# Will this change to a Trainium2 kernel pass its check?

The kernel runs 3 model parts in a row (whispe, codegen350, persimmon) on the 8 cores of one Trainium2 chip. It is written with Tile and Bass and kept as a source tree under src/, which a build step joins into one file. The check builds it, runs it in the instruction-level simulator with the race detector on, and compares the outputs with a reference. The source before the change passes.

## The change

~~~diff
--- a/src/codegen350/config.py
+++ b/src/codegen350/config.py
@@ -4,7 +4,7 @@
 CHUNKS = 8
 ROUND = {1: 3, 0: 4}
 HEADS = Attention(keys=512, causal=True, piece0={3: 18, 4: 22}, score_banks=(2, 3), mix_bank=7, halves=True)
-LOADS = "wq wk wv wo wu0 wu1 wd0 wd1".split()
+LOADS = "wq wk wv wo wu0 wu1 wu2 wu3 wd0 wd1 wd2 wd3".split()
 Q0 = 9
 AUG0 = 12
 def load(name):
--- a/src/codegen350/ffn.py
+++ b/src/codegen350/ffn.py
@@ -5,8 +5,8 @@
 def up(K, b, m):
     i, mem = ROUND[b], K.mem
     if i == 3 and m == 0:
-        K.pe.wait_ge(*landed(K, load("wu0")))
-        K.pe.wait_ge(*landed(K, load("wu1")))
+        for j in range(4):
+            K.pe.wait_ge(*landed(K, load(f"wu{j}")))
     ffn.up(K, i, m, mem.wu2, CHUNKS, lambda c: quadnorm.gathered(K, b, c))
 def gelu(K, b, pair):
     for t in (2 * pair, 2 * pair + 1):
@@ -19,7 +19,7 @@
     i = ROUND[b]
     K.pe.wait_ge(K.sem.ge, 4 * i + 4)
     if i == 3:
-        for name in ("wo", "wd0", "wd1"):
+        for name in ("wo", "wd0", "wd1", "wd2", "wd3"):
             K.pe.wait_ge(*landed(K, load(name)))
     for T in range(2):
         ffn.down(K, i, 0, T, terms(K, b)[0], stop=False)
--- a/src/codegen350/loads.py
+++ b/src/codegen350/loads.py
@@ -5,7 +5,7 @@
     return [
         *[(chunked(t[:]), by_chunk(w(n))) for t, n in ((m.wq2, "w_q"), (m.wk2, "w_k"), (m.wv2, "w_v"))],
         (m.wo2[:], w("w_o")[:, :]),
-        *[(chunked(m.wu2[:])[:, j : j + 2], wu[:, j : j + 2]) for j in (0, 2)],
-        *[(m.wd2[:, k : k + 2], wd[:, k : k + 2]) for k in (0, 2)],
+        *[(chunked(m.wu2[:])[:, j], wu[:, j]) for j in range(4)],
+        *[(m.wd2[:, k], wd[:, k]) for k in range(4)],
     ]
 
--- a/src/persimmon/config.py
+++ b/src/persimmon/config.py
@@ -3,8 +3,7 @@
 NAME = "persimmon_"
 CHUNKS, TILES, PIECES = 16, 8, 4
 BLOCK = 5
-LOADS = [*(f"wu{i}" for i in range(8)), *(f"wd{i}" for i in range(8)), "bd"]
-GROUPS_OF_WU = 2
+LOADS = [*(f"wu{c}" for c in range(16)), *(f"wd{k}{n}" for k in range(8) for n in range(2)), "bd"]
 def load(name):
     return len(FIRST) + len(SECOND) + LOADS.index(name)
 
--- a/src/persimmon/ffn.py
+++ b/src/persimmon/ffn.py
@@ -9,8 +9,7 @@
 def up(K, m):
     def rhs(c):
         if m == 0:
-            if c % 2 == 0:
-                K.pe.wait_ge(*landed(K, load(f"wu{c // 2}")))
+            K.pe.wait_ge(*landed(K, load(f"wu{c}")))
             wait_chunk(K, c)
         return K.mem.h3[:, c, :]
     ffn.up(K, BLOCK, m, K.mem.wu3, CHUNKS, rhs)
@@ -30,7 +29,8 @@
     if (n, T) == (0, 0):
         K.pe.wait_ge(K.sem.sq, 8)
         for k in range(8):
-            K.pe.wait_ge(*landed(K, load(f"wd{k}")))
+            for half in range(2):
+                K.pe.wait_ge(*landed(K, load(f"wd{k}{half}")))
     ffn.down(K, BLOCK, n, T, terms(K)[:4], stop=False)
 def terms(K):
     return [(hid(K)[:, k, :], K.mem.wd3[:, k, :]) for k in range(8)]
--- a/src/persimmon/loads.py
+++ b/src/persimmon/loads.py
@@ -3,10 +3,9 @@
     S, m, w = K.sem, K.mem, lambda n: K.ins["persimmon_" + n]
     wu = w("w_up").rearrange("(f j p u) n -> p (f j) u n", f=2, j=4, u=2)
     wd = w("w_down").rearrange("(k p) n -> p k n", p=128)
-    up = m.wu3[:].rearrange("p (g u) n -> p g u n", u=2)
     return [
-        *[(up[:, g], wu[:, g]) for g in range(8)],
-        *[(m.wd3[:, k], wd[:, k], (S.q, 9) if k < 6 else (S.zp, 3)) for k in range(8)],
+        *[(m.wu3[:, c], wu[:, c // 2, c % 2]) for c in range(16)],
+        *[(m.wd3[:, k, cols], wd[:, k, cols], (S.q, 9) if k < 6 else (S.zp, 3)) for k in range(8) for cols in (slice(0, 1024), slice(1024, 2048))],
         (m.bd3[:], row(w("b_down")), (S.up, 12)),
     ]
 
--- a/src/schedule.py
+++ b/src/schedule.py
@@ -111,8 +111,10 @@
         quadnorm.combine(K, 2 + b)
         norm2.finish(K, b - 1)
         pieces1(K, b)
+        if b == 1:
+            deal1(K, b)
         quadnorm.turn(K, 2 + b, b - 1)
-        deal1(K, b)
+    deal1(K, 2)
     out1.send(K, 0)
     out1.send(K, 1)
 def pieces1(K, b):
@@ -181,10 +183,10 @@
         if m % 2:
             ffn3.relu(K, m - 1)
             ffn3.relu(K, m)
-        if m == 5:
-            for f in (3, 4):
+        if m in (1, 5):
+            for f in (0, 1, 2) if m == 1 else (3, 4):
                 K.dve.wait_ge(K.sem.r_y[f], SHARED)
-            K.dve.nop().then_inc(K.sem.got1, 1)
+            K.dve.nop().then_inc(K.sem.got0 if m == 1 else K.sem.got1, 1)
         if m == 2:
             out2.add(K, 0)
             out2.send(K, 0)
@@ -199,9 +201,6 @@
     out3.send(K, 3)
 def finish(K):
     S = K.sem
-    for f in range(3):
-        K.sp.wait_ge(S.r_y[f], SHARED)
-    K.sp.nop().then_inc(S.got0, 1)
     K.pool.wait_ge(S.sent, 23 * SENT)
     K.pool.wait_ge(S.sent_p0, 6 * SENT)
     K.pool.wait_ge(S.sent_p1, 4 * SENT)
@@ -215,8 +214,8 @@
 def weights(K):
     stream.stream(K, 0, loads1.first_loads(K))
     stream.stream(K, first.load("wo0"), loads1.loads(K))
-    stream.stream(K, second.load("wq"), loads2.loads(K), depth=4)
-    stream.stream(K, third.load("wu0"), loads3.loads(K), depth=4)
+    stream.stream(K, second.load("wq"), loads2.loads(K), depth=2)
+    stream.stream(K, third.load("wu0"), loads3.loads(K), depth=2)
 def layers(K):
     S, m = K.sem, K.mem
     prelude(K)
~~~

## Review

The change splits weight loads, lowers the stream depth from 4 to 2, moves deal1 and moves the got0 wait. The question here is where deal1 stands in src/schedule.py, from line 80 on.

~~~text
$ cat -n src/schedule.py | sed -n '80,159p'
80	                quadnorm.combine(K, 0)
81	                oproj.finish(K, 0)
82	            if b == 2 and k == 3:
83	                quadnorm.turn(K, 0, 0)
84	            if b and k == 4:
85	                oproj.project(K, b - 1)
86	        if b < 2:
87	            attention.maxima_row(K, A, b + 1, b + 1)
88	        attention.values(K, A, b, b, 5)
89	        if b == 0:
90	            exchange.wait_hello(K)
91	        oproj.deal_mix(K, b)
92	    quadnorm.combine(K, 1)
93	def whispe_ffn(K):
94	    oproj.finish(K, 1)
95	    quadnorm.turn(K, 1, 1)
96	    for m in range(4):
97	        ffn1.up(K, 0, m)
98	    oproj.project(K, 2)
99	    ffn1.down_first(K, 0)
100	    quadnorm.combine(K, 2)
101	    oproj.finish(K, 2)
102	    pieces1(K, 0)
103	    deal1(K, 0)
104	    quadnorm.turn(K, 2, 2)
105	    for b in (1, 2):
106	        for m in range(4):
107	            ffn1.up(K, b, m)
108	        out1.add(K, b - 1)
109	        norm2.read(K, b - 1)
110	        ffn1.down_first(K, b)
111	        quadnorm.combine(K, 2 + b)
112	        norm2.finish(K, b - 1)
113	        pieces1(K, b)
114	        quadnorm.turn(K, 2 + b, b - 1)
115	        deal1(K, b)
116	    out1.send(K, 0)
117	    out1.send(K, 1)
118	def pieces1(K, b):
119	    for n, T in ffn1.PIECES:
120	        ffn1.down(K, b, n, T)
121	def deal1(K, b):
122	    for n in range(2):
123	        ffn1.deal(K, b, n)
124	def codegen(K):
125	    A = second.HEADS
126	    for b in range(2):
127	        qkv2.project(K, b)
128	        qkv2.take(K, b)
129	        qkv2.rotate(K, b)
130	        qkv2.turn_values(K, b)
131	    ffn2.up(K, 1, 0)
132	    ffn2.up(K, 1, 1)
133	    ffn2.gelu(K, 1, 0)
134	    out1.add(K, 2)
135	    out1.send(K, 2)
136	    qkv2.wait_heads(K)
137	    attention.score_half(K, A, 3, 1, 0)
138	    ffn2.up(K, 1, 2)
139	    attention.score_half(K, A, 3, 1, 1)
140	    ffn2.up(K, 1, 3)
141	    ffn2.gelu(K, 1, 1)
142	    attention.maxima_row(K, A, 3, 1)
143	    K.act.preload_act_table_set("natural_log_exp_and_others")
144	    for k in range(4):
145	        ffn2.up(K, 0, k)
146	        attention.piece(K, A, 3, 1, k)
147	        if k:
148	            attention.values(K, A, 3, 1, k - 1)
149	    attention.values(K, A, 3, 1, 3)
150	    ffn2.mixed(K, 1)
151	    ffn2.down_first(K, 1)
152	    pieces2(K, 1)
153	    ffn2.wait_pieces(K)
154	    for T in range(2):
155	        attention.score_half(K, A, 4, 0, T)
156	    out2.add(K, 1)
157	    norm3.read(K)
158	    attention.maxima_row(K, A, 4, 0)
159	    attention.piece(K, A, 4, 0, 0)
~~~

Lines 80 to 159 showed deal1, but not yet the other changed lines. This look asks what order the last third of src/schedule.py gives to the r_y waits, the got0 increment and the stream calls.

~~~text
$ cat -n src/schedule.py | sed -n '160,235p'
160	    quadnorm.combine(K, 5)
161	    norm3.finish(K)
162	    attention.piece(K, A, 4, 0, 1)
163	    attention.values(K, A, 4, 0, 0)
164	    attention.values(K, A, 4, 0, 1)
165	    quadnorm.turn(K, 5, 2)
166	    ffn2.mixed(K, 0)
167	    for pair in range(2):
168	        ffn2.gelu(K, 0, pair)
169	    ffn2.down_first(K, 0)
170	    pieces2(K, 0)
171	    out2.send(K, 1)
172	def pieces2(K, b):
173	    for n in range(2):
174	        for T in range(2):
175	            ffn2.down(K, b, n, T)
176	        ffn2.deal(K, b, n)
177	def persimmon(K):
178	    norm3.gain(K)
179	    for m in range(8):
180	        ffn3.up(K, m)
181	        if m % 2:
182	            ffn3.relu(K, m - 1)
183	            ffn3.relu(K, m)
184	        if m == 5:
185	            for f in (3, 4):
186	                K.dve.wait_ge(K.sem.r_y[f], SHARED)
187	            K.dve.nop().then_inc(K.sem.got1, 1)
188	        if m == 2:
189	            out2.add(K, 0)
190	            out2.send(K, 0)
191	    for n in range(4):
192	        for T in range(2):
193	            ffn3.down_first(K, n, T)
194	            if n and T:
195	                out3.add(K, n - 1)
196	                out3.send(K, n - 1)
197	            ffn3.down(K, n, T)
198	    out3.add(K, 3)
199	    out3.send(K, 3)
200	def finish(K):
201	    S = K.sem
202	    for f in range(3):
203	        K.sp.wait_ge(S.r_y[f], SHARED)
204	    K.sp.nop().then_inc(S.got0, 1)
205	    K.pool.wait_ge(S.sent, 23 * SENT)
206	    K.pool.wait_ge(S.sent_p0, 6 * SENT)
207	    K.pool.wait_ge(S.sent_p1, 4 * SENT)
208	    for n in range(3):
209	        K.dve.wait_ge(S.r_z[n], SHARED)
210	    K.dve.nop().then_inc(S.got2, 1)
211	    K.act.wait_ge(S.r_z[3], SHARED)
212	    K.act.nop().then_inc(S.last, 1)
213	    K.pool.nop().then_inc(S.fin, 1)
214	    K.act.nop().then_inc(S.fin, 1)
215	def weights(K):
216	    stream.stream(K, 0, loads1.first_loads(K))
217	    stream.stream(K, first.load("wo0"), loads1.loads(K))
218	    stream.stream(K, second.load("wq"), loads2.loads(K), depth=4)
219	    stream.stream(K, third.load("wu0"), loads3.loads(K), depth=4)
220	def layers(K):
221	    S, m = K.sem, K.mem
222	    prelude(K)
223	    done = {(S.got0, 1): [K.y0[:, :]], (S.got1, 1): [K.y1[:, :]], (S.got2, 1): [K.y2[:, :]], (S.last, 1): [K.y2b[:, :]], (S.fin, 2): [*(t[:] for t in m.placed), m.psum[:]]}
224	    with K.tc.tile_critical(name="layers", done=done):
225	        weights(K)
226	        whispe_heads(K)
227	        whispe_rounds(K)
228	        whispe_ffn(K)
229	        codegen(K)
230	        persimmon(K)
231	        finish(K)
232	    K.sp.dma_start(out=K.outs[0][:, :], in_=K.y0[:, :])
233	    K.sp.dma_start(out=K.outs[1][:, :], in_=K.y1[:, :])
234	    K.sp.dma_start(out=K.outs[2][:, 0:1536], in_=K.y2[:, :])
235	    K.sp.dma_start(out=K.outs[2][:, 1536:2048], in_=K.y2b[:, :])
~~~

The lines of src/schedule.py did not show the stream itself. This look asks which lines of src/ name stream, landed, r_y, got0 or got1, so that each waiter and each increment is listed.

~~~text
$ grep -rnE 'got0|got1|landed|stream\.|r_y|GROUPS_OF_WU' src
src/schedule.py:186:                K.dve.wait_ge(K.sem.r_y[f], SHARED)
src/schedule.py:187:            K.dve.nop().then_inc(K.sem.got1, 1)
src/schedule.py:203:        K.sp.wait_ge(S.r_y[f], SHARED)
src/schedule.py:204:    K.sp.nop().then_inc(S.got0, 1)
src/schedule.py:216:    stream.stream(K, 0, loads1.first_loads(K))
src/schedule.py:217:    stream.stream(K, first.load("wo0"), loads1.loads(K))
src/schedule.py:218:    stream.stream(K, second.load("wq"), loads2.loads(K), depth=4)
src/schedule.py:219:    stream.stream(K, third.load("wu0"), loads3.loads(K), depth=4)
src/schedule.py:223:    done = {(S.got0, 1): [K.y0[:, :]], (S.got1, 1): [K.y1[:, :]], (S.got2, 1): [K.y2[:, :]], (S.last, 1): [K.y2b[:, :]], (S.fin, 2): [*(t[:] for t in m.placed), m.psum[:]]}
src/common/stream.py:12:def landed(K, k):
src/common/fold.py:22:    place_rows(K, dst, K.mem.y[:, f, :], K.sem.r_y[f])
src/common/sems.py:14:    sent sent_p0 sent_p1 got0 got1 got2 last fin
src/common/sems.py:22:    r_y0 r_y1 r_y2 r_y3 r_y4
src/common/sems.py:36:        self.r_y = [getattr(self, f"r_y{f}") for f in range(5)]
src/whispe/norm_in.py:2:from src.common.stream import landed
src/whispe/norm_in.py:7:    K.dve.wait_ge(*landed(K, load(f"x{i}")))
src/whispe/ffn.py:2:from src.common.stream import landed
src/whispe/ffn.py:9:            K.pe.wait_ge(*landed(K, load("wu0")))
src/whispe/ffn.py:10:            K.pe.wait_ge(*landed(K, load("wu1")))
src/whispe/ffn.py:22:        K.pe.wait_ge(*landed(K, load("wd0")))
src/whispe/ffn.py:30:            K.pe.wait_ge(*landed(K, load("wd1")))
src/whispe/qkv.py:2:from src.common.stream import landed
src/whispe/qkv.py:14:        K.pe.wait_ge(*landed(K, load(name)))
src/whispe/qkv.py:20:    K.pe.wait_ge(*landed(K, load("wv")))
src/whispe/oproj.py:5:from src.common.stream import landed
src/whispe/oproj.py:19:            K.dve.wait_ge(*landed(K, load(f"xq{j}")))
src/whispe/oproj.py:25:            K.pe.wait_ge(*landed(K, load(f"wo{s // 2}")))
src/persimmon/config.py:7:GROUPS_OF_WU = 2
src/persimmon/ffn.py:4:from src.common.stream import landed
src/persimmon/ffn.py:13:                K.pe.wait_ge(*landed(K, load(f"wu{c // 2}")))
src/persimmon/ffn.py:33:            K.pe.wait_ge(*landed(K, load(f"wd{k}")))
src/persimmon/out.py:3:from src.common.stream import landed
src/persimmon/out.py:12:        K.pe.wait_ge(*landed(K, load("bd")))
src/codegen350/ffn.py:4:from src.common.stream import landed
src/codegen350/ffn.py:8:        K.pe.wait_ge(*landed(K, load("wu0")))
src/codegen350/ffn.py:9:        K.pe.wait_ge(*landed(K, load("wu1")))
src/codegen350/ffn.py:23:            K.pe.wait_ge(*landed(K, load(name)))
src/codegen350/qkv.py:4:from src.common.stream import landed
src/codegen350/qkv.py:17:        K.pe.wait_ge(*landed(K, load(name)))
~~~

The old got0 sits on SP in finish at schedule.py:202-204, and weights queues all four streams at 216-219 before any layer. The question now is how src/common/stream.py computes landed, which semaphores it rotates over, what depth guards, and on which engine.

~~~text
$ cat -n src/common/stream.py | sed -n '1,60p'
1	from src.common.sems import RING
2	def stream(K, first, loads, depth=RING):
3	    ring = K.sem.ring
4	    for k, (dst, src, *gates) in enumerate(loads, first):
5	        for gate in gates:
6	            K.sp.wait_ge(*gate)
7	        if k >= RING:
8	            K.sp.wait_ge(ring[k % RING], 16 * (k // RING))
9	        if k >= depth and depth < RING:
10	            K.sp.wait_ge(ring[(k - depth) % RING], 16 * ((k - depth) // RING + 1))
11	        K.sp.dma_start(out=dst, in_=src).then_inc(ring[k % RING], 16)
12	def landed(K, k):
13	    return K.sem.ring[k % RING], 16 * (k // RING + 1)
14	def by_chunk(ap):
15	    return ap.rearrange("(j p u) n -> p j u n", j=4, u=2)
16	def chunked(t):
17	    return t.rearrange("p (j u) n -> p j u n", u=2)
~~~

stream.py:4-13 gave it: SP waits gates, then the ring reuse, then the load depth back; landed is ring index k modulo RING with 16 per lap. This look asks where src/ places wu3, wd3, wu2, wd2 and bd3, and who else reads them.

~~~text
$ grep -rnE 'wu3|wd3|wu2|wd2|bd3|wq2|wk2|wv2|wo2' src
src/common/arena.py:17:A3, END_A3 = lay(BASE, ("wd3", [128, 8, 2048], BF))
src/common/arena.py:22:    ("h3", [128, 16, 256], BF), ("relu3", [128, 4, 256], F32), ("bd3", [1, 2048], BF),
src/common/arena.py:26:    ("wq2", [128, 8, 128], BF), ("wk2", [128, 8, 128], BF), ("wv2", [128, 8, 128], BF),
src/common/arena.py:27:    ("wo2", [128, 1024], BF), ("wu2", [128, 8, 512], BF), ("wd2", [128, 4, 1024], BF),
src/common/arena.py:29:D, END_D = lay(END_C, ("wu3", [128, 16, 1024], BF))
src/common/arena.py:50:assert A3["wd3"][2] + 6 * 4096 <= A["wq1"][2]
src/whispe/config.py:5:LOADS = "x0 x1 wq x2 x3 wk wv x4 x5 wo0 wo1 wo2 wo3 xq0 xq1 xq2 xq3 wu0 wu1 wd0 wd1".split()
src/persimmon/ffn.py:16:    ffn.up(K, BLOCK, m, K.mem.wu3, CHUNKS, rhs)
src/persimmon/ffn.py:36:    return [(hid(K)[:, k, :], K.mem.wd3[:, k, :]) for k in range(8)]
src/persimmon/loads.py:6:    up = m.wu3[:].rearrange("p (g u) n -> p g u n", u=2)
src/persimmon/loads.py:9:        *[(m.wd3[:, k], wd[:, k], (S.q, 9) if k < 6 else (S.zp, 3)) for k in range(8)],
src/persimmon/loads.py:10:        (m.bd3[:], row(w("b_down")), (S.up, 12)),
src/persimmon/out.py:16:        K.pe.matmul(out[rows_of(j)], lhsT=m.ones[0:1, 0:32], rhs=m.bd3[0:1, 512 * n + 128 * j : 512 * n + 128 * j + 128], start=True, stop=False)
src/codegen350/ffn.py:10:    ffn.up(K, i, m, mem.wu2, CHUNKS, lambda c: quadnorm.gathered(K, b, c))
src/codegen350/ffn.py:17:    return [(K.mem.hid[:, b, k, :], K.mem.wd2[:, k, :]) for k in range(4)], [(K.mem.mixT[:, ROUND[b], :], K.mem.wo2)]
src/codegen350/loads.py:6:        *[(chunked(t[:]), by_chunk(w(n))) for t, n in ((m.wq2, "w_q"), (m.wk2, "w_k"), (m.wv2, "w_v"))],
src/codegen350/loads.py:7:        (m.wo2[:], w("w_o")[:, :]),
src/codegen350/loads.py:8:        *[(chunked(m.wu2[:])[:, j : j + 2], wu[:, j : j + 2]) for j in (0, 2)],
src/codegen350/loads.py:9:        *[(m.wd2[:, k : k + 2], wd[:, k : k + 2]) for k in (0, 2)],
src/codegen350/qkv.py:16:    for out, w, name in zip(outs, (m.wq2, m.wk2, m.wv2), ("wq", "wk", "wv")):
~~~

The index order of names and loads agrees, and arena.py:17-29 places wd3 in A3 and wu3 in D, with an assertion at line 50 on the first six wd3 rows. This look asks who else lies at those offsets.

~~~text
$ cat -n src/common/arena.py | sed -n '1,75p'
1	from math import prod
2	from concourse import mybir
3	from src.common.kit import BF, F32
4	BASE, TOP = 16512, 229344
5	def lay(at, *rows):
6	    plan = {}
7	    for name, shape, dtype in rows:
8	        plan[name] = (shape, dtype, at)
9	        at += (prod(shape[1:]) * (4 if dtype == F32 else 2) + 31) // 32 * 32
10	    return plan, at
11	A, END_A = lay(
12	    BASE,
13	    ("x", [128, 6, 1024], BF), ("h1", [128, 8, 768], BF),
14	    ("wq1", [128, 8, 128], BF), ("wk1", [128, 8, 128], BF), ("wv1", [128, 8, 128], BF),
15	    ("bv1", [1, 128], BF), ("bo1", [1, 1024], BF),
16	)
17	A3, END_A3 = lay(BASE, ("wd3", [128, 8, 2048], BF))
18	B, END_B = lay(END_A, ("wo1", [128, 8, 1024], BF), ("wu1", [128, 8, 512], BF), ("wd1", [128, 4, 1024], BF))
19	B2, END_B2 = lay(
20	    END_A,
21	    ("turn_q", [128, 2, 256], BF), ("turn_1", [128, 2, 256], F32), ("turn_2", [128, 2, 256], F32), ("turn_v", [128, 256], BF),
22	    ("h3", [128, 16, 256], BF), ("relu3", [128, 4, 256], F32), ("bd3", [1, 2048], BF),
23	)
24	C, END_C = lay(
25	    END_B,
26	    ("wq2", [128, 8, 128], BF), ("wk2", [128, 8, 128], BF), ("wv2", [128, 8, 128], BF),
27	    ("wo2", [128, 1024], BF), ("wu2", [128, 8, 512], BF), ("wd2", [128, 4, 1024], BF),
28	)
29	D, END_D = lay(END_C, ("wu3", [128, 16, 1024], BF))
30	E, END_E = lay(
31	    END_D,
32	    ("ident", [128, 128], BF), ("ones", [128, 128], BF), ("sel", [128, 2, 32], BF),
33	    ("quad", [128, 4, 32], F32), ("mask_qk", [128, 128], BF), ("mask_kq", [128, 128], BF),
34	    ("swap", [128, 128], BF), ("s16", [128, 16], F32), ("s32", [128, 32], F32), ("half", [128, 1], F32),
35	    ("veca", [9, 256], BF), ("vecb", [24, 256], BF), ("cola", [128, 4, 9], F32), ("colb", [128, 4, 24], F32),
36	    ("bd1", [1, 1024], BF), ("bd2", [1, 1024], BF),
37	    ("vecq", [128, 256], BF), ("spread", [128, 128], BF), ("tableq", [128, 4, 256], BF),
38	    ("cos", [128, 512], BF), ("sin", [128, 512], BF), ("rcos", [128, 4, 16], BF), ("rsin", [128, 4, 16], BF),
39	    ("stat1", [128, 6, 2, 6], F32), ("mv1", [128, 6, 2], F32), ("rstd1", [128, 6], F32),
40	    ("qn", [128, 768], BF), ("kn", [128, 768], BF), ("qa", [128, 2, 768], BF), ("ka", [128, 2, 768], BF), ("v", [128, 6, 128], BF),
41	    ("mcol", [128, 2, 4], BF), ("pT", [128, 4, 2, 256], BF), ("lnsum", [128, 256], F32), ("rsum", [128, 256], F32),
42	    ("mixT", [128, 5, 256], BF), ("mixg", [128, 3, 8, 32], BF), ("xq", [128, 3, 256], BF), ("z", [128, 3, 256], F32),
43	    ("stat", [128, 6, 6], F32), ("mv", [128, 6, 2], F32), ("var", [128, 6], F32), ("rstd", [128, 6], F32),
44	    ("cent", [128, 2, 256], F32), ("hq", [128, 2, 256], BF), ("hT", [128, 6, 256], BF),
45	    ("every", [128, 3, 8, 256], BF), ("hid", [128, 2, 4, 256], BF), ("part", [128, 2, 2, 1024], BF), ("pe", [128, 3, 2, 1024], BF),
46	    ("y", [128, 5, 256], BF), ("y3", [128, 4, 128], BF),
47	)
48	E0, _ = lay(E["pe"][2], ("wide", [128, 2, 4, 128], BF))
49	PRELUDE = ("s16", "s32", "veca")
50	assert A3["wd3"][2] + 6 * 4096 <= A["wq1"][2]
51	assert END_A3 <= END_A and END_B2 <= END_B and END_E <= TOP, (END_A3 - END_A, END_B2 - END_B, END_E - TOP)
52	class Arena:
53	    def __init__(self, nc, stack):
54	        stack.enter_context(nc.sbuf_tensor("arena", [128, TOP - BASE], mybir.dt.uint8))
55	        self.psum = stack.enter_context(nc.psum_tensor("banks", [128, 8 * 512], F32))
56	        self.placed = []
57	        for plan in (A, A3, B, B2, C, D, E, E0):
58	            for name, (shape, dtype, at) in plan.items():
59	                t = nc.alloc_sbuf_tensor_at(name, shape, dtype, offset=at)
60	                setattr(self, name, t)
61	                if name not in PRELUDE:
62	                    self.placed.append(t)
63	    def bank(self, i, n=1):
64	        return self.psum[:, 512 * i : 512 * (i + n)]
~~~

arena.py:11-28 put wd3 rows 6 and 7 over wq1 to bo1 and bd3 over wu1, and each split load keeps the gate of its row. Open hazards: moved deal1 counts, got0 wait on DVE, slower loads. This look asks what ffn1.deal and down do.

~~~text
$ cat -n src/whispe/ffn.py | sed -n '1,60p'
1	from src.common import ffn, quadnorm
2	from src.common.stream import landed
3	from src.whispe.config import CHUNKS, load
4	PIECES = ((0, 0), (0, 1), (1, 0), (1, 1))
5	def up(K, b, m):
6	    if m == 0:
7	        K.pe.wait_ge(*quadnorm.arrived(K, b))
8	        if b == 0:
9	            K.pe.wait_ge(*landed(K, load("wu0")))
10	            K.pe.wait_ge(*landed(K, load("wu1")))
11	            K.act.wait_ge(K.sem.colv, 1)
12	    ffn.up(K, b, m, K.mem.wu1, CHUNKS, lambda c: quadnorm.gathered(K, b, c))
13	    if m % 2:
14	        for t in (m - 1, m):
15	            ffn.gelu(K, b, t, K.mem.colb[:, 2 + t % 2, t // 2 : t // 2 + 1], K.mem.hid[:, b % 2, t, :])
16	def terms(K, b):
17	    return [(K.mem.hid[:, b % 2, k, :], K.mem.wd1[:, k, :]) for k in range(4)]
18	def down_first(K, b):
19	    S = K.sem
20	    K.pe.wait_ge(S.ge, 4 * b + 2)
21	    if b == 0:
22	        K.pe.wait_ge(*landed(K, load("wd0")))
23	    for n, T in PIECES:
24	        ffn.down(K, b, n, T, terms(K, b)[:2], stop=False)
25	def down(K, b, n, T):
26	    S, mem = K.sem, K.mem
27	    if (n, T) == (0, 0):
28	        K.pe.wait_ge(S.ge, 4 * b + 4)
29	        if b == 0:
30	            K.pe.wait_ge(*landed(K, load("wd1")))
31	    ffn.down(K, b, n, T, terms(K, b)[2:], start=False)
32	    sent = [(S.sent_p0, 32)] if b == 2 and n == 0 else []
33	    ffn.keep(K, b, n, T, mem.part[:, b % 2, T, 512 * n : 512 * n + 512], sent)
34	def deal(K, b, n):
35	    S, mem, half = K.sem, K.mem, slice(512 * n, 512 * n + 512)
36	    ffn.deal(K, b, n, mem.pe[:, b, :, half], mem.part[:, b % 2, :, half], S.r_p[b][n], (S.sent_p0, S.sent_p1)[b % 2])
~~~

deal1 for b=1 now precedes turn 3. The question is which engines and counters common/ffn.py uses for keep and deal.

~~~text
$ cat -n src/common/ffn.py | sed -n '1,60p'
1	from src.common.exchange import deal_rows
2	from src.common.kit import ACT, halves_first
3	def slot_of(K, t):
4	    return K.mem.bank(t % 4 // 2)[:, 256 * (t % 2) : 256 * (t % 2) + 256]
5	def up(K, i, m, weight, chunks, rhs):
6	    S, t = K.sem, 4 * i + m
7	    if t >= 4 and t % 2 == 0:
8	        K.pe.wait_ge(S.ge, t - 2)
9	    for c in range(chunks):
10	        ins = K.pe.matmul(slot_of(K, t), lhsT=weight[:, c, 128 * m : 128 * m + 128], rhs=rhs(c), start=c == 0, stop=c == chunks - 1)
11	    ins.then_inc(S.up, 1)
12	def gelu(K, i, m, bias, hid):
13	    S, t = K.sem, 4 * i + m
14	    K.act.wait_ge(S.up, t + 2 - t % 2)
15	    if i >= 2 and m == 0:
16	        K.act.wait_ge(S.dn, 4 * (i - 1))
17	    K.act.activation(out=halves_first(hid), in_=slot_of(K, t), func=ACT.Gelu_apprx_tanh, bias=bias).then_inc(S.ge, 1)
18	def down(K, i, n, T, terms, start=True, stop=True):
19	    S, d = K.sem, 4 * i + 2 * n + T
20	    e = d // 2
21	    if e >= 2 and start:
22	        K.pe.wait_ge((S.ea, S.ev)[T], e - 1)
23	    for k, (l, r) in enumerate(terms):
24	        ins = K.pe.matmul(
25	            K.mem.bank(2 + d % 4), lhsT=l[:, 128 * T : 128 * T + 128], rhs=r[:, 512 * n : 512 * n + 512],
26	            start=start and k == 0, stop=stop and k == len(terms) - 1,
27	        )
28	    if stop:
29	        ins.then_inc(S.dn, 1)
30	def keep(K, i, n, T, dst, sent=()):
31	    S, d = K.sem, 4 * i + 2 * n + T
32	    eng = (K.act, K.dve)[T]
33	    for gate in sent:
34	        eng.wait_ge(*gate)
35	    eng.wait_ge(S.dn, d + 1)
36	    (K.act.copy if T == 0 else K.dve.tensor_copy)(out=dst, in_=K.mem.bank(2 + d % 4)).then_inc((S.ea, S.ev)[T], 1)
37	def deal(K, i, n, dst, src, arrival, sent):
38	    S, e = K.sem, 2 * i + n
39	    K.pool.wait_ge(S.ea, e + 1)
40	    K.pool.wait_ge(S.ev, e + 1)
41	    deal_rows(K, dst, src, arrival, sent)
~~~

common/ffn.py:37-41 shows deal as Pool alone, after ea and ev. For the moved got0 wait it matters who writes y and who sends it. This look asks which lines of src/ hold the sends of y, their waits and the semaphores yq, fo, r_p, sent_p0 and sent_p1.

~~~text
$ grep -rnE 'place_rows|fold\.|\.yq|\.fo\b|r_p\b|sent_p|r_z|y0\b|y1\b|y2b?\b|mem\.y\b|m\.y\b' src
src/main.py:20:        K.y0 = nc.dram_tensor("y0_rows", [768, 1024], BF, addr_space="Shared")
src/main.py:21:        K.y1 = nc.dram_tensor("y1_rows", [512, 1024], BF, addr_space="Shared")
src/main.py:22:        K.y2 = nc.dram_tensor("y2_rows", [256, 1536], BF, addr_space="Shared")
src/main.py:23:        K.y2b = nc.dram_tensor("y2_last", [256, 512], BF, addr_space="Shared")
src/schedule.py:206:    K.pool.wait_ge(S.sent_p0, 6 * SENT)
src/schedule.py:207:    K.pool.wait_ge(S.sent_p1, 4 * SENT)
src/schedule.py:209:        K.dve.wait_ge(S.r_z[n], SHARED)
src/schedule.py:211:    K.act.wait_ge(S.r_z[3], SHARED)
src/schedule.py:223:    done = {(S.got0, 1): [K.y0[:, :]], (S.got1, 1): [K.y1[:, :]], (S.got2, 1): [K.y2[:, :]], (S.last, 1): [K.y2b[:, :]], (S.fin, 2): [*(t[:] for t in m.placed), m.psum[:]]}
src/schedule.py:232:    K.sp.dma_start(out=K.outs[0][:, :], in_=K.y0[:, :])
src/schedule.py:233:    K.sp.dma_start(out=K.outs[1][:, :], in_=K.y1[:, :])
src/schedule.py:234:    K.sp.dma_start(out=K.outs[2][:, 0:1536], in_=K.y2[:, :])
src/schedule.py:235:    K.sp.dma_start(out=K.outs[2][:, 1536:2048], in_=K.y2b[:, :])
src/common/fold.py:1:from src.common.exchange import HERE, place_rows
src/common/fold.py:6:        K.pe.wait_ge(S.yq, f)
src/common/fold.py:11:        K.pe.wait_ge(S.r_p[f][n], HERE)
src/common/fold.py:15:    t.then_inc(S.fo, 1)
src/common/fold.py:18:    K.dve.wait_ge(S.fo, f + 1)
src/common/fold.py:19:    K.dve.tensor_tensor(out=m.y[:, f, :], in0=m.bank(6)[:, 0:256], in1=residual, op=ALU.add).then_inc(S.yq, 1)
src/common/fold.py:21:    K.pool.wait_ge(K.sem.yq, f + 1)
src/common/fold.py:22:    place_rows(K, dst, K.mem.y[:, f, :], K.sem.r_y[f])
src/common/exchange.py:15:def place_rows(K, dst, src, arrival):
src/common/sems.py:14:    sent sent_p0 sent_p1 got0 got1 got2 last fin
src/common/sems.py:22:    r_y0 r_y1 r_y2 r_y3 r_y4
src/common/sems.py:23:    r_z0 r_z1 r_z2 r_z3
src/common/sems.py:34:        self.r_p = [[getattr(self, f"r_p{f}{n}") for n in range(2)] for f in range(5)]
src/common/sems.py:37:        self.r_z = [getattr(self, f"r_z{n}") for n in range(4)]
src/whispe/ffn.py:32:    sent = [(S.sent_p0, 32)] if b == 2 and n == 0 else []
src/whispe/ffn.py:36:    ffn.deal(K, b, n, mem.pe[:, b, :, half], mem.part[:, b % 2, :, half], S.r_p[b][n], (S.sent_p0, S.sent_p1)[b % 2])
src/whispe/out.py:4:    fold.fold(K, b, b, K.mem.bd1)
src/whispe/out.py:6:    fold.output_rows(K, b, K.mem.z[:, b, :])
src/whispe/out.py:8:    fold.send_rows(K, b, K.y0[block(b), :])
src/persimmon/norm.py:6:    K.dve.wait_ge(K.sem.yq, ROWS + 1)
src/persimmon/norm.py:7:    quadnorm.read(K, 5, K.mem.y[:, ROWS, :])
src/persimmon/norm.py:10:    quadnorm.finish(K, 5, K.mem.y[:, ROWS, :])
src/persimmon/ffn.py:41:    sent = [(S.sent_p0, 96), (S.sent_p1, 64)] if n == 0 else []
src/persimmon/out.py:1:from src.common.exchange import HERE, place_rows
src/persimmon/out.py:10:        K.pe.wait_ge(S.yq, 5)
src/persimmon/out.py:19:        K.pe.matmul(out[rows_of(j)], lhsT=m.ident[:, rows_of(src)], rhs=m.y[:, ROWS, quarter(j % 2, 128)], start=False, stop=False)
src/persimmon/out.py:29:    dst = K.y2b[:, :] if n == PIECES - 1 else K.y2[:, 512 * n : 512 * n + 512]
(49 lines in all)
~~~

The moved got0 wait depends on the frames that fold sends, since the r_y grep pointed to src/common/fold.py:22. This look asks what fold adds, stores and sends, on which engines and with which waits.

~~~text
$ cat -n src/common/fold.py | sed -n '1,40p'
1	from src.common.exchange import HERE, place_rows
2	from src.common.kit import ALU, quarter, rows_of
3	def fold(K, f, slot, bias):
4	    S, m, out = K.sem, K.mem, K.mem.bank(6)[:, 0:256]
5	    if f:
6	        K.pe.wait_ge(S.yq, f)
7	        K.pe.wait_ge(S.hs, f + 3 if f < 3 else f + 2)
8	    for j in range(4):
9	        K.pe.matmul(out[rows_of(j)], lhsT=m.ones[0:1, 0:32], rhs=bias[0:1, quarter(j)], start=True, stop=False)
10	    for n in range(2):
11	        K.pe.wait_ge(S.r_p[f][n], HERE)
12	        for T in range(2):
13	            for j in (2 * n, 2 * n + 1):
14	                t = K.pe.matmul(out[rows_of(j)], lhsT=m.sel[:, T, :], rhs=m.pe[:, slot, T, quarter(j)], start=False, stop=T == 1)
15	    t.then_inc(S.fo, 1)
16	def output_rows(K, f, residual):
17	    S, m = K.sem, K.mem
18	    K.dve.wait_ge(S.fo, f + 1)
19	    K.dve.tensor_tensor(out=m.y[:, f, :], in0=m.bank(6)[:, 0:256], in1=residual, op=ALU.add).then_inc(S.yq, 1)
20	def send_rows(K, f, dst):
21	    K.pool.wait_ge(K.sem.yq, f + 1)
22	    place_rows(K, dst, K.mem.y[:, f, :], K.sem.r_y[f])
~~~

fold.py:6-22 shows y sends on Pool after yq. For the overlap, the wd3 gates are q at 9 and zp at 3. This look asks which PE reads in src/whispe/qkv.py stand ahead of the increments of q, and who reads bv1 and the h1 chunks.

~~~text
$ cat -n src/whispe/qkv.py | sed -n '1,50p'
1	from src.common.kit import ACT, block, heads
2	from src.common.stream import landed
3	from src.whispe.config import load
4	from src.whispe.norm_in import wait_chunk
5	def bank_qk(K, b):
6	    return K.mem.bank(4 + b % 2)
7	def bank_v(K, b):
8	    return K.mem.bank(6 + b % 2)[:, 0:256]
9	def project(K, b):
10	    S, m, o = K.sem, K.mem, bank_qk(K, b)
11	    if b == 2:
12	        K.pe.wait_ge(S.qe, 3)
13	    for x, (w, name) in enumerate(((m.wq1, "wq"), (m.wk1, "wk"))):
14	        K.pe.wait_ge(*landed(K, load(name)))
15	        for c in range(8):
16	            if x == 0:
17	                wait_chunk(K, b, c)
18	            ins = K.pe.matmul(o[:, 256 * x : 256 * x + 256], lhsT=w[:, c, :], rhs=m.h1[:, c, block(b)], start=c == 0, stop=c == 7)
19	        ins.then_inc(S.q, 1)
20	    K.pe.wait_ge(*landed(K, load("wv")))
21	    for T in range(2):
22	        out, at = bank_v(K, b)[:, 128 * T : 128 * T + 128], 256 * b + 128 * T
23	        K.pe.matmul(out, lhsT=m.ones[0:1, 0:128], rhs=m.bv1[:], start=True, stop=False)
24	        for c in range(8):
25	            ins = K.pe.matmul(out, lhsT=m.h1[:, c, at : at + 128], rhs=m.wv1[:, c, :], start=False, stop=c == 7)
26	    ins.then_inc(S.q, 1)
27	def keep(K, b, x):
28	    S, m = K.sem, K.mem
29	    K.act.wait_ge(S.q, 3 * b + max(x + 1, 2))
30	    if x == 2:
31	        K.act.copy(out=m.v[:, 2 * b : 2 * b + 2, :], in_=bank_v(K, b).rearrange("p (T c) -> p T c", T=2)).then_inc(S.qe, 1)
32	        return
33	    dst, apart = ((m.qn, m.qa), (m.kn, m.ka))[x]
34	    bias = m.cola[:, 2 + x, 8:9]
35	    K.act.activation(out=dst[:, block(b)], in_=bank_qk(K, b)[:, 256 * x : 256 * x + 256], func=ACT.Identity, bias=bias).then_inc(S.qe, 1)
36	    if b == 0:
37	        K.pool.wait_ge(S.pw1, 6)
38	    K.pool.wait_ge(S.qe, 3 * b + x + 1)
39	    for h in range(2):
40	        K.pool.tensor_copy(out=apart[0:64, h, block(b)], in_=dst[heads(h), block(b)]).then_inc(S.aug, 1)
~~~

qkv.py:18-26 puts the reads of h1, wq1 and wv1 before q 9; the other wd3 gate is zp at 3. This look asks whether the bo1 read in src/whispe/oproj.py stands ahead of the increment of zp on PE, and what Pool does in deal_mix.

~~~text
$ cat -n src/whispe/oproj.py | sed -n '1,60p'
1	from src.common import quadnorm
2	from src.common.attention import mix
3	from src.common.exchange import HERE, deal_tokens
4	from src.common.kit import ALU, quarter, rows_of
5	from src.common.stream import landed
6	from src.whispe.config import HEADS, load
7	def deal_mix(K, b):
8	    S, m = K.sem, K.mem
9	    mix(K, HEADS, b, b)
10	    K.pool.wait_ge(S.mix, b + 1)
11	    deal_tokens(K, m.mixg[:, b], m.mixT[:, b, :], S.r_mix[b])
12	def project(K, b):
13	    S, m, out = K.sem, K.mem, K.mem.bank(7)[:, 0:256]
14	    if b:
15	        K.pe.wait_ge(S.hs, b)
16	    else:
17	        K.pe.wait_ge(S.colv, 2)
18	        for j in range(4):
19	            K.dve.wait_ge(*landed(K, load(f"xq{j}")))
20	    for j in range(4):
21	        K.pe.matmul(out[rows_of(j)], lhsT=m.ones[0:1, 0:32], rhs=m.bo1[0:1, quarter(j)], start=True, stop=False)
22	    K.pe.wait_ge(S.r_mix[b], HERE)
23	    for s in range(8):
24	        if b == 0 and s % 2 == 0:
25	            K.pe.wait_ge(*landed(K, load(f"wo{s // 2}")))
26	        for j in range(4):
27	            ins = K.pe.matmul(out[rows_of(j)], lhsT=m.mixg[:, b, s, :], rhs=m.wo1[:, s, quarter(j)], start=False, stop=s == 7)
28	    ins.then_inc(S.zp, 1)
29	    K.dve.wait_ge(S.zp, b + 1)
30	    K.dve.tensor_tensor(out=m.z[:, b, :], in0=out, in1=m.xq[:, b, :], op=ALU.add).then_inc(S.zc, 1)
31	    K.dve.wait_ge(S.zc, b + 1)
32	    quadnorm.read(K, b, m.z[:, b, :])
33	def finish(K, b):
34	    m = K.mem
35	    if b == 0:
36	        K.dve.wait_ge(K.sem.tq4, 2)
37	    quadnorm.finish(K, b, m.z[:, b, :], m.tableq[:, 0, :], m.tableq[:, 1, :])
~~~

qkv.py:18-26 and oproj.py:21-28 put the reads of h1, wq1, wv1 and bo1 before q 9 and zp 3; done at schedule.py:223 lists semaphore values with their tensors, without its full rules being read. The question is whether the check agrees that no hazard fires.

## Verdict

1. The change splits loads, sets depth 2, moves deal1(1) before turn 3 and moves got0 from SP to DVE.
2. Ring: stream.py:7-13 uses one index for load and landed. Names and loads agree in order, and each piece is waited for by the changed ffn code. Depth 2 waits on an earlier load, so it makes no cycle.
3. Overlap: arena.py:11-17 puts wd3 rows 0-5 over x and h1, rows 6-7 over wq1 to bo1. Each half keeps its gate; whispe/qkv.py:18-26 and oproj.py:21-28 put the reads of h1 and of wq1 to bo1 before q 9 and zp 3; the reads of x were not printed. bd3 keeps up 12.
4. deal1(1): common/ffn.py:37-41 is Pool alone, after ea and ev, whose keeps precede turn 3. sent_p1 counts are unchanged. pe slot 1 is apart from wide (slot 0).
5. got0, the weightiest risk: DVE waits for r_y 0-2, sent on Pool (fold.py:20-22) by out1.send at schedule.py:116-135, before persimmon. No cycle was found; got1 also comes from DVE.
6. Open: the full rules of done and the rest of persimmon/out.py were not read; both likely harmless.

Forecast: passes.

## The check

~~~text
tile_stack_whispe_codegen350_persimmon.py: 32 modules, 1231 lines
Relative error of output 0 in the simulator: 3.331e-03
Relative error of output 1 in the simulator: 4.745e-03
Relative error of output 2 in the simulator: 5.641e-03
1 passed
~~~

## What the pass rests on

The check passed, with relative errors of 3.331e-03 to 5.641e-03, so no hazard fired. got0 now rests on DVE waits for r_y 0 to 2. This look asks whether docs describe the race detector as treating sends on one queue as ordered.

~~~text
$ grep -rnE '[Rr]ace detect|RaceCondition|SemaphoreRace' docs
(library or docs, not printed)
~~~

This look asks for the exact lines in the changed src/schedule.py that hold the DVE waits for r_y and the end of the kernel.

~~~text
$ cat -n src/schedule.py | sed -n '178,216p'
178	        ffn2.deal(K, b, n)
179	def persimmon(K):
180	    norm3.gain(K)
181	    for m in range(8):
182	        ffn3.up(K, m)
183	        if m % 2:
184	            ffn3.relu(K, m - 1)
185	            ffn3.relu(K, m)
186	        if m in (1, 5):
187	            for f in (0, 1, 2) if m == 1 else (3, 4):
188	                K.dve.wait_ge(K.sem.r_y[f], SHARED)
189	            K.dve.nop().then_inc(K.sem.got0 if m == 1 else K.sem.got1, 1)
190	        if m == 2:
191	            out2.add(K, 0)
192	            out2.send(K, 0)
193	    for n in range(4):
194	        for T in range(2):
195	            ffn3.down_first(K, n, T)
196	            if n and T:
197	                out3.add(K, n - 1)
198	                out3.send(K, n - 1)
199	            ffn3.down(K, n, T)
200	    out3.add(K, 3)
201	    out3.send(K, 3)
202	def finish(K):
203	    S = K.sem
204	    K.pool.wait_ge(S.sent, 23 * SENT)
205	    K.pool.wait_ge(S.sent_p0, 6 * SENT)
206	    K.pool.wait_ge(S.sent_p1, 4 * SENT)
207	    for n in range(3):
208	        K.dve.wait_ge(S.r_z[n], SHARED)
209	    K.dve.nop().then_inc(S.got2, 1)
210	    K.act.wait_ge(S.r_z[3], SHARED)
211	    K.act.nop().then_inc(S.last, 1)
212	    K.pool.nop().then_inc(S.fin, 1)
213	    K.act.nop().then_inc(S.fin, 1)
214	def weights(K):
215	    stream.stream(K, 0, loads1.first_loads(K))
216	    stream.stream(K, first.load("wo0"), loads1.loads(K))
~~~

The docs grep did not show whether the detector orders sends on one queue; schedule.py:187-189 in the changed kernel holds the waits ahead of got0. The question is whether got0 still orders the copy of y0 when the r_y2 wait comes only in finish.

At schedule.py:186-189 the DVE waits for r_y 0 to 2 guard the got0 increment, which under the done table (line 223 before the change) admits the SP copy of y0 to outs[0]. Patch: the wait for r_y2 moves behind the got0 increment, to the r_z waits in finish, so the semaphore is still waited for and no count changes. The rows that the cores send for frame 2 are then not ordered before the SP copy reads y0. The race detector should report a RaceCondition on y0_rows, even if the rows land early enough in time.

~~~diff
--- a/src/schedule.py
+++ b/src/schedule.py
@@ -184,7 +184,7 @@
             ffn3.relu(K, m - 1)
             ffn3.relu(K, m)
         if m in (1, 5):
-            for f in (0, 1, 2) if m == 1 else (3, 4):
+            for f in (0, 1) if m == 1 else (3, 4):
                 K.dve.wait_ge(K.sem.r_y[f], SHARED)
             K.dve.nop().then_inc(K.sem.got0 if m == 1 else K.sem.got1, 1)
         if m == 2:
@@ -204,6 +204,7 @@
     K.pool.wait_ge(S.sent, 23 * SENT)
     K.pool.wait_ge(S.sent_p0, 6 * SENT)
     K.pool.wait_ge(S.sent_p1, 4 * SENT)
+    K.dve.wait_ge(S.r_y[2], SHARED)
     for n in range(3):
         K.dve.wait_ge(S.r_z[n], SHARED)
     K.dve.nop().then_inc(S.got2, 1)
~~~

The check should fail with a data race: a RaceCondition between the remote write of frame 2 into y0_rows and the SP copy that reads y0 after got0.

~~~text
tile_stack_whispe_codegen350_persimmon.py: 32 modules, 1232 lines
E   concourse.bass_interp.WorkerRaceCondition: Worker process crashed during simulation: 1 (exit code 1), 2 (exit code 1), 3 (exit code 1), 4 (exit code 1), 5 (exit code 1), 6 (exit code 1), 7 (exit code 1), 8 (exit code 1)
E   Worker 1 raised bass_rust.RaceCondition: Multi-core race on y0_rows: prior op issued by core 0, current op issued by core 0 (detected on core 0)
E   READ(y0_rows) without proper synchronization with prior op WRITE(y0_rows) that updates r_y2 to 4, but this READ only waited on r_y2 >= 0. The current op is SDMA packets on HWDGE queue of SP (qSPDynamicHW) engines 0,1,2,3,4,5,6,7,8,9,10,11,12,13,14,15 (#66 on engine 0).
E   Prior Instruction I-1913 :  PL RemoteDMABroadcastHostgenTriggerAnt wait:S[yq]>=3 out=[dt.bfloat16@y0_rows_set+524288:[[1, 1], [1, 262144]]] in=[dt.bfloat16@timed_kernel/y_169_set+512:[[1280, 128], [1, 256]]] contiguous_bytes=512 remote_sem=198 remote_sem_name=r_y2 local_sem_update=SyncUpdate(sync_type='semaphore', id=164, ant_name='sent', update_mode='sem-add-imm', update_value=16, update_reg=None) src_stride_d=0 src_stride_i=8388608 src_stride_j=262144 dst_stride_s=65536 dst_stride_i=512 dst_stride_j=2048 dim_i=4 dim_j=32 dst_shared=True cce=0 cce_dtype=0 replica_group_size=8 port_peer_only=False  layer=timed_kernel
E   Current Instruction I-2732 :  SP DMACopy wait:S[DMAHW3_88]>=32 out=[dt.bfloat16@out_0_set:[[24576, 32], [1, 24576]]] in=[dt.bfloat16@y0_rows_set:[[24576, 32], [1, 24576]]] queue=qSPDynamicHW mode=Copy oob_is_err=True cce_op=AluOpType.bypass single_packet=False ant_dge_precooked=False  update:S[DMAHW3_88]+=16 layer=timed_kernel
E   Prior WRITE AP: PhysicalAccessPattern(ap=[[1024, 32], [256, 4], [1, 256]], offset=524288, dtype=dt.bfloat16, dynamic_ap_info=None, memref='y0_rows', memsetref='y0_rows_set', shape_register=None, bass_ap=None)
E   Current READ AP: PhysicalAccessPattern(ap=[[24576, 32], [1, 24576]], offset=0, dtype=dt.bfloat16, dynamic_ap_info=None, memref='y0_rows', memsetref='y0_rows_set', shape_register=None, bass_ap=None)
E   Shadow view of prior WRITE:1052
E   Shadow view of current READ:1231
E   Prior Instruction Traceback:
E     File "test_sim_stack_whispe_codegen350_persimmon.py", line 1161, in test_tile_stack_whispe_codegen350_persimmon
E       _rtest()
E     File "test_sim_stack_whispe_codegen350_persimmon.py", line 867, in test_tile_stack_whispe_codegen350_persimmon
E       _ret = tile_stack_whispe_codegen350_persimmon_kernel(tc, ins, outs)
E     File "src/main.py:24, in tile_stack_whispe_codegen350_persimmon_kernel
E       schedule__layers(K)
E     File "src/schedule.py:229, in schedule__layers
E       schedule__codegen(K)
E     File "src/schedule.py:137, in schedule__codegen
E       whispe_out__send(K, 2)
E     File "src/whispe/out.py:8, in whispe_out__send
E       common_fold__send_rows(K, b, K.y0[common_kit__block(b), :])
E     File "src/common/fold.py:22, in common_fold__send_rows
E       common_exchange__place_rows(K, dst, K.mem.y[:, f, :], K.sem.r_y[f])
E     File "src/common/exchange.py:16, in common_exchange__place_rows
E       common_exchange___send(K, dst, src, arrival, K.sem.sent, repeat="R (j t) c -> S (R t) (j c)", sizes={"j": 4})
E     File "src/common/exchange.py:8, in common_exchange___send
E       K.pool.remote_dma_broadcast_einops(dst, src, remote_sem=arrival, local_sem=sent, **pattern)
E     File "concourse/bass.py", line 830, in remote_dma_broadcast_einops
E   Current Instruction Traceback:
E     File "test_sim_stack_whispe_codegen350_persimmon.py", line 1161, in test_tile_stack_whispe_codegen350_persimmon
E       _rtest()
E     File "test_sim_stack_whispe_codegen350_persimmon.py", line 867, in test_tile_stack_whispe_codegen350_persimmon
E       _ret = tile_stack_whispe_codegen350_persimmon_kernel(tc, ins, outs)
E     File "src/main.py:24, in tile_stack_whispe_codegen350_persimmon_kernel
E       schedule__layers(K)
E     File "src/schedule.py:232, in schedule__layers
E       K.sp.dma_start(out=K.outs[0][:, :], in_=K.y0[:, :])
E   caused by RuntimeError: in instruction I-2732: OpDebugInfo(OpDebugInfoData { op_name: None, tensorizer_id: None, filename: Some("tile_stack_whispe_codegen350_persimmon.py"), lineno: Some(1204), bass_funcname: Some("schedule__layers"), kernel_name: Some("test_tile_stack_whispe_codegen350_persimmon:timed_kernel"), 
E   (The other workers' errors are in this exception's `raised`, and on stderr.)
1 failed
~~~

## Why

The changed src/schedule.py waits on DVE for r_y0, r_y1 and r_y2 at m == 1 in persimmon, then raises got0, which the done table ties to K.y0; SP copies y0 to outs[0] after the section. That kernel passed. With only the r_y2 wait moved to finish, behind the got0 increment, the run failed with a RaceCondition: the SP copy read y0_rows without synchronization with the frame 2 write that updates r_y2. The runs isolate the place of the r_y2 wait, not the split loads, the depth of 2 or the earlier deal1(1), which the pass covers together. In the two versions that passed, the waits for r_y0 to r_y2 stood ahead of the got0 increment on one engine, SP before and DVE after; with the r_y2 wait behind it, the copy raced.

Read before the verdict: src/schedule.py:80-159, src/schedule.py:160-235, src/common/stream.py:1-60, src/common/arena.py:1-75, src/whispe/ffn.py:1-60, src/common/ffn.py:1-60, src/common/fold.py:1-40, src/whispe/qkv.py:1-50, src/whispe/oproj.py:1-60.
